# Will this change to a Trainium2 kernel pass its check?

The kernel runs 3 model parts in a row (dino, conformer, roberta) on the 8 cores of one Trainium2 chip. It is written with Tile and Bass and kept as a source tree under src/, which a build step joins into one file. The check builds it, runs it in the instruction-level simulator with the race detector on, and compares the outputs with a reference. The source before the change passes.

## The change

~~~diff
--- a/src/common/stream.py
+++ b/src/common/stream.py
@@ -7,7 +7,7 @@
         self.nbytes = 2
         for n in self.shape[1:]:
             self.nbytes *= n
-RATE = 0.8
+RATE = 0.6
 SEMS = 10
 PIECE = 1024
 class Weights:
--- a/src/common/vectors.py
+++ b/src/common/vectors.py
@@ -1,12 +1,13 @@
 from src.common.env import BF16, F32
 class Pack:
-    def __init__(self, env, name, items, rows_at, cols_at, bank, queue=None):
+    def __init__(self, env, name, items, rows_at, cols_at, bank, queues=()):
         self.env, self.name, self.cols_at, self.bank = env, name, cols_at, bank
         self.first, self.used = {}, 0
         self.rows = env.arena.sb(name + "_rows", [128, 128], BF16, rows_at)
-        for key, vec in items:
+        for i, (key, vec) in enumerate(items):
+            queue = queues[i % len(queues)] if queues else env.nc.sync
             n = vec.shape[-1] // 128
-            (queue or env.nc.sync).dma_start(out=self.rows[self.used : self.used + n, :], in_=vec.rearrange("(c p) -> c p", p=128))
+            queue.dma_start(out=self.rows[self.used : self.used + n, :], in_=vec.rearrange("(c p) -> c p", p=128))
             self.first[key] = self.used
             self.used += n
         assert self.used <= 128, self.used
--- a/src/dino/layer.py
+++ b/src/dino/layer.py
@@ -45,10 +45,11 @@
         go(first, 2)
         share = Share(env, [self.k[:], self.v[:]], 4)
         env.consts.settle()
+        go(first, 1)
         self.cols = self.vectors.pack.flip()
         self.cols.scale("b_q", c.HALF_CHUNKS, c.SCALE)
         keys = project.keys(self, h, 0)
-        for stage, count in ((first, 1), (second, 1), (first, 1), (second, 1), (keys, 1), (second, 1), (third, 1), (second, 1), (third, 1), (keys, 2), (third, 2), (keys, 3)):
+        for stage, count in ((second, 1), (first, 1), (second, 1), (keys, 1), (second, 1), (third, 1), (second, 1), (third, 1), (keys, 2), (third, 2), (keys, 3)):
             go(stage, count)
         main, extra = c.key_views(self.k)
         flat = lambda ap: ap.rearrange("p c n -> p (c n)")
--- a/src/dino/plan.py
+++ b/src/dino/plan.py
@@ -44,7 +44,7 @@
     def __init__(self, env, plan):
         ins = {k[5:]: v for k, v in env.ins.items() if k.startswith("dino_")}
         names = ("g_a", "b_a", "b_q", "b_k", "b_v", "g_m", "b_m", "b_gate", "b_up")
-        self.pack = Pack(env, "d_cols", [(n, ins[n][:]) for n in names], plan.pack_rows, plan.cols, FLIP[1], env.nc.scalar)
+        self.pack = Pack(env, "d_cols", [(n, ins[n][:]) for n in names], plan.pack_rows, plan.cols, TURN[-1], (env.nc.scalar, env.nc.gpsimd))
     def later(self, env, plan):
         ins = {k[5:]: v for k, v in env.ins.items() if k.startswith("dino_")}
         self.scale = {n: broadcast(env, "d_" + n, ins[n][:], at) for n, at in plan.scale.items()}
~~~

## Review

The diff moves the flip of the dino pack from bank FLIP[1] to TURN[-1], splits its loads over the scalar and gpsimd queues, and advances stage first before the flip. Where are FLIP, TURN, Pack, flip and RATE defined and used in src/?

~~~text
$ grep -rnE '\bFLIP\b|\bTURN\b|Pack\(|\.flip\(|\bRATE\b|pack_rows|settle\(' src
src/dino/layer.py:44:        first, second, third = (norm(self, self.x_in[t], t, h, "g_a", "b_a", p.FLIP) for t in range(3))
src/dino/layer.py:47:        env.consts.settle()
src/dino/layer.py:48:        self.cols = self.vectors.pack.flip()
src/dino/layer.py:89:        steps = [settle(self, sums[t], t, h, "g_m", "b_m", p.FLIP_SETTLE[t]) for t in range(3)]
src/dino/settle.py:37:def settle(layer, s, t, h, gain, bias, banks):
src/dino/project.py:9:        ps = env.arena.ps("d_proj", [128, n], F32, env.arena.next(p.TURN))
src/dino/project.py:26:        ps = env.arena.ps("d_proj", [128, n], F32, env.arena.next(p.TURN))
src/dino/project.py:38:        ps = env.arena.ps("d_val", [128, 384], F32, env.arena.next(p.TURN))
src/dino/plan.py:6:TURN = (0, 1, 2, 3, 4, 5)
src/dino/plan.py:9:FLIP = (6, 7)
src/dino/plan.py:25:        self.pack_rows, self.cols = spare.take(256), spare.take(512)
src/dino/plan.py:47:        self.pack = Pack(env, "d_cols", [(n, ins[n][:]) for n in names], plan.pack_rows, plan.cols, FLIP[1], env.nc.scalar)
src/dino/attention.py:31:                self.flip(i - 2, self.s[i + 1])
src/dino/attention.py:54:                self.probs[i].flip(ps[:, j, :], 0, slice(128 * (first + j), 128 * (first + j) + 128))
src/dino/ffn.py:4:def up(layer, h, hidden, block, first, n, banks=p.TURN):
src/common/stream.py:10:RATE = 0.8
src/common/stream.py:60:        self.credit = min(self.credit + RATE * free, 4.0)
src/common/consts.py:24:    def settle(self):
src/roberta/model.py:28:                steps = [settle(layer, sums[t], mid, h, t, "g_m", "b_m") for t in range(2)]
src/roberta/layer.py:12:        self.cols, self.bias = vectors.pack.flip(), vectors.bias
src/roberta/layer.py:36:        side = chain(self.out[0], settle(self, sums[0], h, new, 0, "g_a", "b_a"))
src/roberta/layer.py:40:        return new, settle(self, sums[1], h, new, 1, "g_a", "b_a")
src/roberta/settle.py:25:def settle(layer, s, h, new, t, gain, bias):
src/roberta/project.py:8:    ps = env.arena.ps("r_proj", [128, c.HALF_CHUNKS, 128], F32, env.arena.next(p.TURN) if bank is None else bank)
src/roberta/project.py:32:    ps = env.arena.ps("r_val", [128, c.HALF], F32, env.arena.next(p.TURN))
src/roberta/project.py:40:    return mlp.up(layer.env, layer.key("w_up"), h, hidden, tokens, ACT.Gelu_apprx_tanh, lambda m: layer.cols.col("b_up", m), p.TURN, last)
src/roberta/plan.py:6:TURN = (4, 5, 6)
src/roberta/plan.py:26:        self.pack_rows, self.cols = values.several(2, 256), values.several(2, 512)
src/roberta/plan.py:42:        self.pack = Pack(env, f"r{i}_cols", [(n, ins[n][i, :]) for n in names], plan.pack_rows[i % 2], plan.cols[i % 2], 7)
src/roberta/attention.py:17:                self.flip(j - 2)
src/roberta/attention.py:36:                self.p[j].flip(ps[:, 2 * i + kc, :], i, slice(128 * kc, 128 * kc + 128))
src/conformer/turn.py:25:            ps = env.arena.ps("c_turn", [128, 2, 128], BF16, p.FLIP)
src/conformer/turn.py:35:    ps = env.arena.ps("c_proj", shape, F32, env.arena.next(p.TURN))
src/conformer/turn.py:44:    other = env.arena.ps("c_other", shape, F32, env.arena.next(p.TURN))
src/conformer/layer.py:22:        self.cols, self.rest = self.vectors.pack.flip(), self.vectors.rest.flip()
src/conformer/layer.py:23:        self.turn.flip(self)
src/conformer/layer.py:36:    def mlp(self, name, h, settled, new, gain, bias, x_in=(None, None), cols=None, beside=(iter(()), iter(())), at=(0, 1, 4, 7, 11, 13, 14), banks=p.TURN):
src/conformer/layer.py:46:        steps = [settle(self, sums[t], t, 0.5, new, gain, bias, x_in[t], cols) for t in range(2)]
src/conformer/layer.py:70:        side = chain(out[0], settle(self, sums[0], 0, 1.0, new, "g_c", "b_c"))
src/conformer/layer.py:74:        return settle(self, sums[1], 1, 1.0, new, "g_c", "b_c")
(54 lines in all)
~~~

The grep showed TURN as banks 0 to 5 and FLIP as 6 and 7 in src/dino/plan.py, so TURN[-1] is bank 5, and one credit use of RATE at src/common/stream.py line 60. What order do the stages, the pack flip and the keys take in src/dino/layer.py?

~~~text
$ cat -n src/dino/layer.py | sed -n '1,80p'
1	from concourse import bass
2	from src.common.env import ACT, BF16, F32
3	from src.common.exchange import Share, Swap
4	from src.common.stream import names
5	from src.common.sums import Sum, alternate, chunks_of, release
6	from src.common.weave import chain, go, run, weave
7	from src.dino import config as c, plan as p, project
8	from src.dino.attention import Attention
9	from src.dino.ffn import up
10	from src.dino.plan import Plan, Vectors
11	from src.dino.settle import add_sum, norm, scale_weights, settle
12	class Layer:
13	    def __init__(self, env):
14	        self.env, self.plan = env, Plan()
15	        self.load_x()
16	        self.vectors = Vectors(env, self.plan)
17	    def tile(self, name, shape, at, dtype=BF16):
18	        return self.env.arena.sb("d_" + name, shape, dtype, at)
19	    def load_x(self):
20	        env = self.env
21	        self.q = self.tile("q", [128, c.HEADS, c.TOKENS], self.plan.q)
22	        env.nc.gpsimd.memset(self.q[:], 0.0)
23	        pair, x = env.rank // 2, env.ins["dino_x"]
24	        first = (pair * c.MAIN, pair * c.MAIN + 128, pair * c.EXTRA + 4 * c.MAIN)
25	        self.x_in = []
26	        for i, (_, rows) in enumerate(c.TILES):
27	            t = self.tile(f"xin{i}", [128, c.WIDTH], self.plan.x_in[i])
28	            env.nc.sync.dma_start(out=t[:rows, :], in_=x[bass.ds(first[i], rows), :])
29	            self.x_in.append(t)
30	        self.x = [self.tile(f"x{i}", [128, c.WIDTH], at, F32) for i, at in enumerate(self.plan.x)]
31	    def sums(self):
32	        plan = self.plan
33	        return [Sum(self.env, "d_sum", rows, c.WIDTH, p.SUMS[t], plan.send[t], plan.recv[t]) for t, (_, rows) in enumerate(c.TILES)]
34	    def rows(self, s, t, swap, acts, name, chunks, bias):
35	        first, rows = c.TILES[t]
36	        weights = chunks_of(self.env, "d_" + name, chunks, 3 if chunks == c.HALF_CHUNKS else 4)
37	        last = {"last": release(self.env, "d_" + name, 3 if chunks == c.HALF_CHUNKS else 4)} if t == 2 else {}
38	        return s.product(lambda kc: acts[:, kc, first : first + rows], weights, self.vectors.bias[bias], swap, alternate(self.env), each=t < 2, **last)
39	    def attend(self):
40	        env, plan = self.env, self.plan
41	        h = self.tile("h", [128, c.CHUNKS, c.TOKENS], plan.h)
42	        self.k = self.tile("k", [128, c.KEYS * c.HALF_CHUNKS], plan.k)
43	        self.v = self.tile("v", [128, c.KEY_CHUNKS, c.HALF], plan.v)
44	        first, second, third = (norm(self, self.x_in[t], t, h, "g_a", "b_a", p.FLIP) for t in range(3))
45	        go(first, 2)
46	        share = Share(env, [self.k[:], self.v[:]], 4)
47	        env.consts.settle()
48	        self.cols = self.vectors.pack.flip()
49	        self.cols.scale("b_q", c.HALF_CHUNKS, c.SCALE)
50	        keys = project.keys(self, h, 0)
51	        for stage, count in ((first, 1), (second, 1), (first, 1), (second, 1), (keys, 1), (second, 1), (third, 1), (second, 1), (third, 1), (keys, 2), (third, 2), (keys, 3)):
52	            go(stage, count)
53	        main, extra = c.key_views(self.k)
54	        flat = lambda ap: ap.rearrange("p c n -> p (c n)")
55	        keys_of = lambda t: lambda s: flat(main[:, 2 * s + t])
56	        values_of = lambda t: lambda s: self.v[:, 2 * s + t, :]
57	        k_slots = main.rearrange("p (s t) c n -> p s t c n", t=2)
58	        v_slots = self.v[:, :8, :].rearrange("p (s t) n -> p s t n", t=2)
59	        env.stream.hold(999)
60	        share.share([keys_of(0)], [k_slots[:, 1:, 0]])
61	        run(project.keys(self, h, 1))
62	        share.share([keys_of(1), lambda s: flat(extra[:, s])], [k_slots[:, 1:, 1], extra[:, 1:]])
63	        run(project.values(self, h, 0))
64	        share.share([values_of(0)], [v_slots[:, 1:, 0]])
65	        run(project.values(self, h, 1), project.values(self, h, 2))
66	        share.share([values_of(1), lambda s: self.v[s * c.EXTRA : (s + 1) * c.EXTRA, 8, :]], [v_slots[:, 1:, 1], self.v[c.EXTRA :, 8, :]])
67	        self.share = share
68	        env.stream.done(*names("d_w_k", 2), *names("d_w_v", 2))
69	        run(weave(chain(project.queries(self, h, 0), project.queries(self, h, 1)), self.copy_x(), (2, 5, 8)))
70	        env.stream.done(*names("d_w_q", 2))
71	        return self.tile("mix", [128, c.HALF_CHUNKS, c.TOKENS], plan.mix)
72	    def copy_x(self):
73	        for t, (_, rows) in enumerate(c.TILES):
74	            self.env.nc.scalar.copy(self.x[t][:rows, :], self.x_in[t][:rows, :])
75	            yield
76	    def project_out(self, mix):
77	        env, plan = self.env, self.plan
78	        attention = Attention(self, mix).steps()
79	        go(attention, 5)
80	        self.share.close()
~~~

Beside the stage order in src/dino/layer.py, the diff edits the Pack constructor in src/common/vectors.py. How does flip of Pack read the rows, which bank does it use, and what does it write?

~~~text
$ cat -n src/common/vectors.py | sed -n '1,60p'
1	from src.common.env import BF16, F32
2	class Pack:
3	    def __init__(self, env, name, items, rows_at, cols_at, bank, queue=None):
4	        self.env, self.name, self.cols_at, self.bank = env, name, cols_at, bank
5	        self.first, self.used = {}, 0
6	        self.rows = env.arena.sb(name + "_rows", [128, 128], BF16, rows_at)
7	        for key, vec in items:
8	            n = vec.shape[-1] // 128
9	            (queue or env.nc.sync).dma_start(out=self.rows[self.used : self.used + n, :], in_=vec.rearrange("(c p) -> c p", p=128))
10	            self.first[key] = self.used
11	            self.used += n
12	        assert self.used <= 128, self.used
13	    def flip(self):
14	        env, r = self.env, self.used
15	        flipped = env.arena.ps(self.name + "_flip", [128, 128], BF16, self.bank)
16	        env.nc.tensor.transpose(flipped[:, :r], self.rows[:r, :], env.consts.ident[:r, :r])
17	        self.cols = env.arena.sb(self.name, [128, 128], F32, self.cols_at)
18	        env.nc.vector.tensor_copy(self.cols[:, :r], flipped[:, :r])
19	        return self
20	    def scale(self, key, chunks, factor):
21	        i = self.first[key]
22	        self.env.nc.vector.tensor_scalar_mul(self.cols[:, i : i + chunks], self.cols[:, i : i + chunks], factor)
23	    def col(self, key, chunk=0):
24	        i = self.first[key] + chunk
25	        return self.cols[:, i : i + 1]
26	    def over(self, key, chunks, n):
27	        i = self.first[key]
28	        return self.cols[:, i : i + chunks].unsqueeze(2).to_broadcast([128, chunks, n])
29	def broadcast(env, name, vec, at):
30	    tile = env.arena.sb(name, [128, vec.shape[-1]], BF16, at)
31	    env.nc.sync.dma_start(out=tile[:], in_=vec.partition_broadcast(128))
32	    return tile
33	def bias_row(env, name, vec, at):
34	    tile = env.arena.sb(name, [1, vec.shape[-1]], BF16, at)
35	    env.nc.sync.dma_start(out=tile[:], in_=vec.unsqueeze(0))
36	    return tile
~~~

The first grep showed pack_rows and cols taken from spare at src/dino/plan.py line 25 and the pack built at line 47. From where are these bytes taken, and who constructs the pack?

~~~text
$ cat -n src/dino/plan.py | sed -n '1,60p'
1	from src.common import layout
2	from src.common.stream import Load, row_blocks
3	from src.common.vectors import Pack, bias_row, broadcast
4	from src.dino import config as c
5	SUMS = ((0, 1, 2), (3, 4, 5), (6,))
6	TURN = (0, 1, 2, 3, 4, 5)
7	SCORES = (0, 3)
8	PFLIP = (6, 7)
9	FLIP = (6, 7)
10	FLIP_SETTLE, TURN_SETTLE = ((0, 1), (3, 4), (6, 7)), (0, 1, 2)
11	class Plan:
12	    def __init__(self):
13	        main, keys, values = layout.MAIN.again(), layout.KEYS.again(), layout.VALUES.again()
14	        small, spare, row = layout.SMALL.again(), layout.SPARE.again(), 2 * c.WIDTH
15	        self.x = main.several(3, 2 * row)
16	        self.h = main.take(2 * c.CHUNKS * c.TOKENS)
17	        self.scale = {n: main.take(row) for n in ("ls_a", "ls_m")}
18	        self.bias = {n: main.take(row) for n in ("b_o", "b_down")}
19	        self.send, self.recv = main.several(3, row), main.several(3, row)
20	        self.x_in = self.recv
21	        self.k, self.v = keys.take(2 * c.HALF_CHUNKS * c.KEYS), values.take(2 * c.KEY_CHUNKS * c.HALF)
22	        self.q, self.mix = small.take(2 * c.HEADS * c.TOKENS), small.take(2 * c.HALF_CHUNKS * c.TOKENS)
23	        self.p, self.diag = small.several(3, 2 * c.KEYS), small.several(2, 256)
24	        self.flipped = spare.several(3, 2 * c.KEYS)
25	        self.pack_rows, self.cols = spare.take(256), spare.take(512)
26	        self.normed = [spare.take(row), self.flipped[0]]
27	        self.normed.append(self.normed[0])
28	        self.hidden = self.k
29	        values = values.again()
30	        self.y, self.gate = values.several(3, row), values.several(2, 4 * c.TOKENS)
31	def loads(ins):
32	    w = {k[5:]: v for k, v in ins.items() if k.startswith("dino_w_")}
33	    out = []
34	    for name in ("w_k", "w_v", "w_q"):
35	        out += row_blocks("d_" + name, w[name], c.WIDTH, 6)
36	    out += row_blocks("d_w_o", w["w_o"], c.HALF, 3)
37	    for i in range(c.BLOCKS):
38	        for name in ("w_gate", "w_up"):
39	            cols = slice(c.BLOCK * i, c.BLOCK * i + c.BLOCK)
40	            out.append(Load(f"d_{name}{i}", w[name][:, cols].rearrange("(c p) n -> p c n", p=128), (128, c.CHUNKS, c.BLOCK)))
41	    out += row_blocks("d_w_down", w["w_down"], c.HIDDEN, 4)
42	    return out
43	class Vectors:
44	    def __init__(self, env, plan):
45	        ins = {k[5:]: v for k, v in env.ins.items() if k.startswith("dino_")}
46	        names = ("g_a", "b_a", "b_q", "b_k", "b_v", "g_m", "b_m", "b_gate", "b_up")
47	        self.pack = Pack(env, "d_cols", [(n, ins[n][:]) for n in names], plan.pack_rows, plan.cols, FLIP[1], env.nc.scalar)
48	    def later(self, env, plan):
49	        ins = {k[5:]: v for k, v in env.ins.items() if k.startswith("dino_")}
50	        self.scale = {n: broadcast(env, "d_" + n, ins[n][:], at) for n, at in plan.scale.items()}
51	        self.bias = {n: bias_row(env, "d_" + n, ins[n][:], at) for n, at in plan.bias.items()}
~~~

The first grep showed RATE read at src/common/stream.py line 60. What does the credit decide, and does a lower rate alter the order of weight loads or the semaphores they use?

~~~text
$ cat -n src/common/stream.py | sed -n '1,80p'
1	from concourse import mybir
2	from src.common.arena import Ring
3	from src.common.env import BF16
4	class Load:
5	    def __init__(self, key, source, shape):
6	        self.key, self.source, self.shape = key, source, list(shape)
7	        self.nbytes = 2
8	        for n in self.shape[1:]:
9	            self.nbytes *= n
10	RATE = 0.8
11	SEMS = 10
12	PIECE = 1024
13	class Weights:
14	    def __init__(self, tiles, per):
15	        self.tiles, self.per = tiles, per
16	    def __getitem__(self, key):
17	        rows, chunk, cols = key
18	        return self.tiles[chunk // self.per][rows, chunk % self.per, cols]
19	    def whole(self):
20	        return [t[:] for t in self.tiles]
21	class Stream:
22	    def __init__(self, env, start, size):
23	        self.env, self.ring = env, Ring(start, size)
24	        self.loads, self.tiles, self.begun, self.pieces = [], {}, 0, []
25	        self.after, self.held, self.credit = None, 0, 0.0
26	        self.sems, self.issued = [env.tc.alloc_semaphore(f"weights{i}") for i in range(SEMS)], 0
27	    def add(self, loads):
28	        self.loads += loads
29	    def pump(self, count, after=None):
30	        for i in range(count):
31	            if not self.pieces and not self.open():
32	                return i
33	            tile, source = self.pieces.pop(0)
34	            sem = self.sems[self.issued % SEMS]
35	            self.issued += 1
36	            with self.env.tc.tile_critical(name="weights", done={(sem, 16): [tile[:]]}) as section:
37	                self.env.nc.sync.dma_start(out=tile[:], in_=source).then_inc(sem, 16)
38	            if after is not None:
39	                info = mybir.DependencyInfo(mybir.DependencyClass.Sync, mybir.DependencyReason.DATA)
40	                self.env.tc.add_manual_dep(section, after.name, info, reason="pace of the weight stream")
41	        return count
42	    def open(self):
43	        if self.begun == len(self.loads):
44	            return False
45	        load = self.loads[self.begun]
46	        at = self.ring.take(load.key, load.nbytes)
47	        if at is None:
48	            return False
49	        _, chunks, width = load.shape
50	        per = max(1, PIECE // width)
51	        for i in range(0, chunks, per):
52	            tile = self.env.arena.sb(f"w_{load.key}_{i}", [128, per, width], BF16, at + 2 * i * width)
53	            self.pieces.append((tile, load.source[:, i : i + per, :]))
54	        self.tiles[load.key] = Weights([tile for tile, _ in self.pieces], per)
55	        self.begun += 1
56	        return True
57	    def tick(self, units):
58	        free = max(0, units - self.held)
59	        self.held = max(0, self.held - units)
60	        self.credit = min(self.credit + RATE * free, 4.0)
61	        if self.after is not None and self.credit >= 1:
62	            self.credit -= self.pump(int(self.credit), self.after)
63	    def hold(self, units):
64	        self.held = max(self.held, units)
65	    def resume(self):
66	        self.held = 0
67	    def get(self, key):
68	        while key not in self.tiles or self.tiles[key] is self.last and self.pieces:
69	            begun, left = self.begun, len(self.pieces)
70	            self.pump(1)
71	            assert (begun, left) != (self.begun, len(self.pieces)), ("the ring is full ahead of", key)
72	        return self.tiles[key]
73	    @property
74	    def last(self):
75	        return self.tiles.get(self.loads[self.begun - 1].key)
76	    def done(self, *keys):
77	        for key in keys:
78	            self.ring.give(key)
79	            del self.tiles[key]
80	def row_blocks(key, w, rows, per):
~~~

src/dino/layer.py shows the patch puts step three of norm before self.cols is assigned at line 48, and TURN[-1] is bank 5 next to arena.next(TURN) of project. Which step of norm in src/dino/settle.py first reads layer.cols?

~~~text
$ cat -n src/dino/settle.py | sed -n '1,60p'
1	from src.common.env import ALU
2	from src.common.flip import flip, scaled
3	from src.common.norms import Moments, normalize
4	from src.common.sums import chunks_of
5	from src.dino import config as c
6	def scale_weights(layer, engine, name, key, count, per, bias):
7	    scale, row = layer.vectors.scale[name], layer.vectors.bias[bias]
8	    engine.tensor_tensor(out=row[:], in0=row[:], in1=scale[0:1, :], op=ALU.mult)
9	    for w in chunks_of(layer.env, key, count, per):
10	        engine.tensor_tensor(out=w, in0=w, in1=scale[:], op=ALU.mult)
11	        yield
12	def add_sum(layer, s, t, out, moments=None):
13	    nc, rows, x = layer.env.nc, c.TILES[t][1], layer.x[t]
14	    for n in range(3):
15	        s.join(n)
16	        nc.vector.tensor_add(out[:rows, s.cols(n)], x[:rows, s.cols(n)], s.acc[n])
17	        if moments:
18	            moments.take(out[:rows, s.cols(n)])
19	        if n < 2:
20	            yield
21	def norm(layer, x, t, h, gain, bias, banks, moments=None):
22	    env = layer.env
23	    first, rows = c.TILES[t]
24	    if moments is None:
25	        moments = Moments(env, rows, 3, c.EPS)
26	        for n in range(3):
27	            moments.take(x[:rows, 512 * n : 512 * n + 512])
28	    mean, rstd = moments.finish()
29	    yield
30	    xn = layer.tile("xn", [128, c.WIDTH], layer.plan.normed[t])
31	    cut = 896
32	    normalize(env, [(xn[:rows, :cut], x[:rows, :cut]), (xn[:rows, cut:], x[:rows, cut:])], mean, rstd, rows)
33	    yield
34	    def evac(j, psum, on_act):
35	        scaled(env, h[:, j, first : first + rows], psum, layer.cols.col(gain, j), layer.cols.col(bias, j), on_act)
36	    yield from flip(env, xn, rows, c.CHUNKS, banks, evac)
37	def settle(layer, s, t, h, gain, bias, banks):
38	    moments = Moments(layer.env, c.TILES[t][1], 3, c.EPS)
39	    yield from add_sum(layer, s, t, layer.x[t], moments)
40	    yield from norm(layer, layer.x[t], t, h, gain, bias, banks, moments)
~~~

Pack.flip was seen to transpose on nc.tensor and copy on nc.vector, and norm receives p.FLIP. Where in src/common are the flip helpers, the bank rotation next and the tile placement defined, and which lines assign the stream's after?

~~~text
$ grep -rnE '^def |^class |    def |ident|\.after|wait_ge|semaphore' src/common
src/common/sums.py:3:class Sum:
src/common/sums.py:4:    def __init__(self, env, name, rows, width, banks, send_at, recv_at):
src/common/sums.py:9:    def landing(self):
src/common/sums.py:11:    def cols(self, n):
src/common/sums.py:13:    def start(self, n, bias):
src/common/sums.py:22:    def product(self, lhsT, weights, bias, exchange, evac, each, per=4, last=lambda kc: None):
src/common/sums.py:44:    def join(self, n):
src/common/sums.py:46:        accumulate(env.nc, self.acc[n], [(env.consts.ident[:r, :r], self.recv[:r, self.cols(n)])], start=False, more=True)
src/common/sums.py:47:def alternate(env, scale=None):
src/common/sums.py:48:    def evac(n, out, psum):
src/common/sums.py:56:def chunks_of(env, key, count, per):
src/common/sums.py:62:def release(env, key, per):
src/common/sums.py:63:    def last(kc):
src/common/flip.py:2:def flip(env, src, rows, chunks, banks, evac):
src/common/flip.py:8:            env.nc.tensor.transpose(ps[:, i, :rows], src[:rows, 128 * c : 128 * c + 128], env.consts.ident[:rows, :rows])
src/common/flip.py:14:def scaled(env, out, src, gain, bias, on_act):
src/common/outputs.py:7:class Collect:
src/common/outputs.py:8:    def __init__(self, env, exchange, put, place):
src/common/outputs.py:10:    def send(self, tiles, rows):
src/common/outputs.py:25:    def keep(self, t, tile):
src/common/outputs.py:27:    def store(self, tiles):
src/common/outputs.py:30:    def on_home(self, stores):
src/common/arena.py:2:class Arena:
src/common/arena.py:3:    def __init__(self, sbuf, psum):
src/common/arena.py:5:    def sb(self, name, shape, dtype, at):
src/common/arena.py:7:    def ps(self, name, shape, dtype, bank):
src/common/arena.py:9:    def next(self, places):
src/common/arena.py:13:class Ring:
src/common/arena.py:14:    def __init__(self, start, size):
src/common/arena.py:16:    def take(self, key, nbytes):
src/common/arena.py:25:    def give(self, key):
src/common/split.py:4:def spec():
src/common/stream.py:4:class Load:
src/common/stream.py:5:    def __init__(self, key, source, shape):
src/common/stream.py:13:class Weights:
src/common/stream.py:14:    def __init__(self, tiles, per):
src/common/stream.py:16:    def __getitem__(self, key):
src/common/stream.py:19:    def whole(self):
src/common/stream.py:21:class Stream:
src/common/stream.py:22:    def __init__(self, env, start, size):
(120 lines in all)
~~~

src/dino/settle.py lines 29 and 33 end the first two steps of norm, and step three enters flip, whose evac at line 35 reads layer.cols. Where in src/common/flip.py does step three yield, before or after evac is called?

~~~text
$ cat -n src/common/flip.py | sed -n '1,40p'
1	from src.common.env import ACT, ALU, BF16
2	def flip(env, src, rows, chunks, banks, evac):
3	    cut = chunks - chunks * 3 // 8
4	    parts = [range(cut), range(cut, chunks)]
5	    pt = [env.arena.ps("flip", [128, len(part), 128], BF16, bank) for part, bank in zip(parts, banks)]
6	    for ps, part in zip(pt, parts):
7	        for i, c in enumerate(part):
8	            env.nc.tensor.transpose(ps[:, i, :rows], src[:rows, 128 * c : 128 * c + 128], env.consts.ident[:rows, :rows])
9	    yield
10	    for on_act, (ps, part) in enumerate(zip(pt, parts)):
11	        for i, c in enumerate(part):
12	            evac(c, ps[:, i, :rows], on_act)
13	    yield
14	def scaled(env, out, src, gain, bias, on_act):
15	    if on_act:
16	        env.nc.scalar.activation(out=out, in_=src, func=ACT.Identity, bias=bias, scale=gain)
17	    else:
18	        env.nc.vector.tensor_scalar(out=out, in0=src, scalar1=gain, scalar2=bias, op0=ALU.mult, op1=ALU.add)
~~~

The list stopped at stream.py and gave Arena.sb, ps and next in src/common/arena.py without their bodies, and no line of stream.after. What does Arena do with a bank given as a number, and does next keep a place that the fixed bank 5 could disturb?

~~~text
$ cat -n src/common/arena.py | sed -n '1,45p'
1	BANK = 2048
2	class Arena:
3	    def __init__(self, sbuf, psum):
4	        self.sbuf, self.psum, self.turn = sbuf, psum, {}
5	    def sb(self, name, shape, dtype, at):
6	        return self.sbuf.tile(list(shape), dtype, name=name, offset=at)
7	    def ps(self, name, shape, dtype, bank):
8	        return self.psum.tile(list(shape), dtype, name=name, offset=bank * BANK)
9	    def next(self, places):
10	        i = self.turn.get(tuple(places), 0)
11	        self.turn[tuple(places)] = i + 1
12	        return places[i % len(places)]
13	class Ring:
14	    def __init__(self, start, size):
15	        self.start, self.size, self.head, self.held = start, size, 0, {}
16	    def take(self, key, nbytes):
17	        nbytes = -(-nbytes // 32) * 32
18	        assert nbytes <= self.size
19	        at = self.head if self.head + nbytes <= self.size else 0
20	        if any(lo < at + nbytes and at < hi for lo, hi in self.held.values()):
21	            return None
22	        self.held[key] = (at, at + nbytes)
23	        self.head = at + nbytes
24	        return self.start + at
25	    def give(self, key):
26	        del self.held[key]
~~~

flip.py line 9 yields after the transposes and before evac, so step three does not read layer.cols; arena.py lines 7 to 12 place a tile by bank number and leave the rotation alone. Where stream.after is set, beyond None at stream.py line 25, stayed unseen. Which lines build a Pack, use gpsimd or pump the stream?

~~~text
$ grep -rnE '[^a-z]Pack\(|gpsimd|pump\(|\.after =|stream = |stream\.(resume|tick)|queue' src
src/dino/layer.py:22:        env.nc.gpsimd.memset(self.q[:], 0.0)
src/dino/plan.py:47:        self.pack = Pack(env, "d_cols", [(n, ins[n][:]) for n in names], plan.pack_rows, plan.cols, FLIP[1], env.nc.scalar)
src/dino/attention.py:22:                self.env.stream.resume()
src/dino/attention.py:33:                self.probs[i - 1].invert(self.layer.plan.diag[i % 2], self.nc.gpsimd)
src/schedule.py:15:    env.stream = Stream(env, layout.RING.start, layout.RING.size)
src/schedule.py:17:    env.stream.pump(36)
src/schedule.py:18:    pace.stream = env.stream
src/common/stream.py:29:    def pump(self, count, after=None):
src/common/stream.py:62:            self.credit -= self.pump(int(self.credit), self.after)
src/common/stream.py:70:            self.pump(1)
src/common/weave.py:2:    stream = None
src/common/weave.py:5:            self.stream.tick(units or 1)
src/common/weave.py:8:            self.stream.after = instruction
src/common/consts.py:9:    env.nc.gpsimd.dma_start(out=tile[:], in_=table[:, :])
src/common/vectors.py:3:    def __init__(self, env, name, items, rows_at, cols_at, bank, queue=None):
src/common/vectors.py:9:            (queue or env.nc.sync).dma_start(out=self.rows[self.used : self.used + n, :], in_=vec.rearrange("(c p) -> c p", p=128))
src/common/env.py:16:        self.stream = None
src/common/norms.py:5:    env.nc.gpsimd.tensor_tensor(out=rstd[:rows, :], in0=safe[:rows, :], in1=env.consts.minus_half[:rows, :], op=ALU.pow)
src/roberta/model.py:18:        env.nc.gpsimd.memset(q[:], 0.0)
src/roberta/plan.py:42:        self.pack = Pack(env, f"r{i}_cols", [(n, ins[n][i, :]) for n in names], plan.pack_rows[i % 2], plan.cols[i % 2], 7)
src/conformer/plan.py:64:        self.pack = Pack(env, "c_cols", items, plan.pack_rows[0], plan.cols[0], FLIP)
src/conformer/plan.py:66:        self.rest = Pack(env, "c_rest", rest, plan.pack_rows[1], plan.cols[1], FLIP)
src/conformer/conv.py:32:            nc.gpsimd.tensor_scalar(out=gate[:], in0=gate[:], scalar1=0.5, scalar2=0.5, op0=ALU.mult, op1=ALU.add)
src/conformer/attention.py:12:        self.env.stream.resume()
~~~

Only src/dino/plan.py line 47 passes a queue to Pack, so the renamed argument meets every caller; src/schedule.py line 17 pumps 36 pieces and src/common/weave.py line 8 sets after. What loads ident in src/common/consts.py, and what does settle order before the transposes of step three?

~~~text
$ cat -n src/common/consts.py | sed -n '1,50p'
1	import numpy as np
2	from concourse import bass
3	from src.common.env import BF16, F32
4	NEIGHBOURS = ((0, 0, 1, 0), (1, 0, 0, 1), (0, 1, 1, 0), (1, 0, 0, 0))
5	BYTES = 1024
6	def square(env, name, array, at):
7	    table = env.nc.inline_tensor(np.ascontiguousarray(array, dtype=np.float32))
8	    tile = env.arena.sb(name, array.shape, BF16, at)
9	    env.nc.gpsimd.dma_start(out=tile[:], in_=table[:, :])
10	    return tile
11	class Consts:
12	    def __init__(self, env, at):
13	        nc = env.nc
14	        self.ident = square(env, "ident", np.eye(128), at)
15	        self.ones = env.arena.sb("ones", [128, 128], BF16, at + 256)
16	        nc.vector.memset(self.ones[:], 1.0)
17	        self.minus_half = env.arena.sb("minus_half", [128, 1], F32, at + 544)
18	        nc.vector.memset(self.minus_half[:], -0.5)
19	        rows = [[1 - r % 2, *NEIGHBOURS[r // 2]] for r in range(8)]
20	        table = nc.inline_tensor(np.array(rows, dtype=np.float32))
21	        self.place = env.arena.sb("place", [128, 5], F32, at + 512)
22	        nc.sync.dma_start(out=self.place[:], in_=table[bass.ds(env.rank, 1), :].partition_broadcast(128))
23	        self.env, self.once_at = env, at + 576
24	    def settle(self):
25	        self.once = self.env.arena.sb("once", [1, 128], BF16, self.once_at)
26	        self.env.nc.vector.tensor_scalar_mul(self.once[:], self.ones[0:1, :], self.place[0:1, 0:1])
27	    def side(self, right, i):
28	        return self.place[:, 1 + 2 * right + i : 2 + 2 * right + i]
~~~

In src/common/stream.py lines 34 to 37 ten semaphores are reused with 16 each, and src/schedule.py line 17 pumps 36 pieces. In which order does src/schedule.py create the layer, the consts and the stream, and when is pacing turned on?

~~~text
$ cat -n src/schedule.py | sed -n '1,60p'
1	from src.common import layout
2	from src.common.consts import Consts
3	from src.common.stream import Stream
4	from src.common.weave import chain, pace, run, weave
5	from src.conformer import plan as conformer_plan
6	from src.conformer.layer import Layer as Conformer
7	from src.dino import plan as dino_plan
8	from src.dino.layer import Layer as Dino
9	from src.handover import first_output, second_output
10	from src.roberta import plan as roberta_plan
11	from src.roberta.model import Model as Roberta
12	def run_all(env):
13	    dino = Dino(env)
14	    env.consts = Consts(env, layout.CONST.start)
15	    env.stream = Stream(env, layout.RING.start, layout.RING.size)
16	    env.stream.add(dino_plan.loads(env.ins) + conformer_plan.loads(env) + roberta_plan.loads(env.ins))
17	    env.stream.pump(36)
18	    pace.stream = env.stream
19	    h, steps = dino.project_out(dino.attend())
20	    conformer = Conformer(env)
21	    last, *ends, swap = dino.mlp(h, steps)
22	    conformer.settle_vectors()
23	    first = conformer.start(dino.y)
24	    run(weave(last, chain(first[0], ends[0]), (0, 1, 2, 2, 3, 3, 3)))
25	    dino.close(swap)
26	    h, settled = conformer.first_half(dino.y, first[1], ends[1], first_output(env, dino.y))
27	    roberta = Roberta(env)
28	    tokens = roberta.input()
29	    settled = conformer.second_half(h, settled, tokens)
30	    roberta.run(tokens, settled, lambda: second_output(env, tokens, roberta.plan))
~~~

src/common/consts.py line 9 loads ident on gpsimd, settle touches only once from ones and place, and src/schedule.py builds Dino, then Consts, then pumps 36 pieces. The library's tracking of DMA and semaphore reuse was not read. Do the stage order, bank 5, the two queues and the lower rate hold up in the check?

## Verdict

1. Step three of norm now precedes pack.flip. settle.py 29-36 and flip.py 6-9 show that it issues transposes into banks 6 and 7 and yields before evac, so layer.cols is read only in the next step, after layer.py 48-49. The list loses one (first, 1), so the total stays four.
2. The old pack flip used bank 7, which step three would now hold with its evac still to come: a cycle of waits. TURN[-1] is bank 5, and arena.py 7-12 places by number without moving the rotation. project.keys is created after the flip; its later tile in bank 5 waits for the copy at vectors.py 18, which is earlier in program order.
3. ident comes from consts.py 9 and the consts exist before attend (schedule.py 14-19); settle does not write ident.
4. Pack rows are now filled from scalar and gpsimd. The slices are disjoint, and the transpose at vectors.py 16 reads the tile. That Tile joins both queues is likely, not read. src/dino/plan.py 47 alone passed a queue, positionally.
5. RATE changes when pieces are issued. get (stream.py 67-72) pumps what is missing, and ring places follow the order of loads. Reuse of ten semaphores goes through tile_critical; its handling in the library was not read and stays open, as does the new place of these loads among other work on sync. It weighs most but likely holds, since consumers stay behind their loads in program order.
Outcome: passes.

Forecast: passes.

## The check

~~~text
tile_stack_dino_conformer_roberta.py: 41 modules, 1731 lines
Relative error of output 0 in the simulator: 3.386e-03
Relative error of output 1 in the simulator: 5.330e-03
Relative error of output 2 in the simulator: 5.830e-03
1 passed
~~~

## What the pass rests on

The changed kernel passed, with relative errors from 3.386e-03 to 5.830e-03, so the hazards traced did not fire; the pass does not show why. Does the pack flip still work when bank 7 is given back to it while step three of norm holds banks 6 and 7?

The bank TURN[-1], which is 5, keeps the pack flip apart from the two tiles of flip.py, which step three of norm now places in banks 6 and 7 before layer.cols exists. With FLIP[1] the pack flip needs bank 7 while the second of these tiles still awaits its evac. That evac comes later in program order and reads layer.cols, which comes from the pack flip. Each waits for the other, so Tile's scheduler should report a deadlock over tile slots at the build.

~~~diff
--- a/src/dino/plan.py
+++ b/src/dino/plan.py
@@ -44,7 +44,7 @@
     def __init__(self, env, plan):
         ins = {k[5:]: v for k, v in env.ins.items() if k.startswith("dino_")}
         names = ("g_a", "b_a", "b_q", "b_k", "b_v", "g_m", "b_m", "b_gate", "b_up")
-        self.pack = Pack(env, "d_cols", [(n, ins[n][:]) for n in names], plan.pack_rows, plan.cols, TURN[-1], (env.nc.scalar, env.nc.gpsimd))
+        self.pack = Pack(env, "d_cols", [(n, ins[n][:]) for n in names], plan.pack_rows, plan.cols, FLIP[1], (env.nc.scalar, env.nc.gpsimd))
     def later(self, env, plan):
         ins = {k[5:]: v for k, v in env.ins.items() if k.startswith("dino_")}
         self.scale = {n: broadcast(env, "d_" + n, ins[n][:], at) for n, at in plan.scale.items()}
~~~

Deadlock at the build is likely: Tile's scheduler should find the d_cols_flip tile waiting for the slot in bank 7 that the flip tile of the first norm still holds, and the simulator should never start.

~~~text
tile_stack_dino_conformer_roberta.py: 41 modules, 1731 lines
E   concourse.bass_interp.DeadlockException: Deadlock detected!
E   Tile d_cols_flip_356 (needed by I-357, InstMatmult from src/common/vectors.py:17) is waiting for a slot of tag 'offset=14336 bytes=2048 bufs=1 align_bytes=32' of pool 'banks' (bufs=1); all of that tag's slots are held by flip_343.
E   If the tiles on a line above must be live at the same time, raise bufs= for their tag or give some of them another tag.
E   If tiles on the same bytes must be live at the same time, give one of them other bytes, for example with offset= or a larger ring window.
Core 0 deadlocked waiting for tile slot d_cols_flip_356 (space=PSUM, bytes=262144, tag=Some("offset=14336 bytes=2048 bufs=1 align_bytes=32_banks_98")) in I-357
(cores stuck: [0]; every core's waits and its program are in check.log)
1 failed
~~~

## Why

In src/dino/layer.py the third step of the first norm now comes before pack.flip. By src/common/flip.py it transposes into the "flip" tiles of banks 6 and 7 and yields before evac, which reads layer.cols, the result of pack.flip. The changed src/dino/plan.py puts d_cols_flip in TURN[-1], bank 5. With FLIP[1], bank 7, put back alone, the build stopped in a deadlock: d_cols_flip_356 waited for the slot at offset 14336, held by flip_343. That run isolates the bank choice; the two load queues and RATE were not tried apart. In these runs the pack flip passed in bank 7 when issued before the first norm's transposes, passed in bank 5 when issued between them and their evac, and deadlocked in bank 7 at that later place.

Read before the verdict: src/dino/layer.py:1-80, src/common/vectors.py:1-60, src/dino/plan.py:1-60, src/common/stream.py:1-80, src/dino/settle.py:1-60, src/common/flip.py:1-40, src/common/arena.py:1-45, src/common/consts.py:1-50, src/schedule.py:1-60.
